# Will this change to a Trainium2 kernel pass its check?

The kernel runs 3 model parts in a row (unet, mamba780, pythia1b) on the 8 cores of one Trainium2 chip. It is written with Tile and Bass and kept as a source tree under src/, which a build step joins into one file. The check builds it, runs it in the instruction-level simulator with the race detector on, and compares the outputs with a reference. The source before the change passes.

## The change

~~~diff
--- a/src/mamba/layer.py
+++ b/src/mamba/layer.py
@@ -1,7 +1,8 @@
 from concourse import mybir
 from src.common.exchange import gather, scatter
-from src.mamba import prep, project, rows, setup, tail
+from src.mamba import mix, prep, project, rows, setup, tail
 from src.mamba.config import CH, GROUP
+WORDS = mybir.dt.int32
 ROWS = "rows"
 def enter(k):
     prep.run(k)
@@ -11,13 +12,14 @@
 def share(k):
     a = k.arena
     tail.partial(k)
-    words = mybir.dt.int32
-    gather(k.tc, [(a["ma.pays"][:, :, :].bitcast(words), a["ma.pay"][:, :].bitcast(words), "R p n -> S p R n", None)])
+    gather(k.tc, [(a["ma.pays"][:, :, :].bitcast(WORDS), a["ma.pay"][:, :].bitcast(WORDS), "R p n -> S p R n", None)])
     prep.wrap(k)
-    tail.finish(k, lambda s: rows.partial(k, s, 0, 12))
+    tail.finish(k, lambda s, part: rows.partial(k, s, 0, 4) if part else mix.rest(k, s))
+def more_rows(k, s, part):
+    rows.partial(k, s, *((4, 7), (7, 12))[part])
 def exchange_rows(k):
-    a = k.arena
-    scatter(k.tc, a["ma.parts"][:, :, :], a["ma.part"][:, :, :, :].rearrange("p s i c -> p (s i c)"), "R p (S x) -> S p R x", stream=ROWS)
+    part, parts = (k.arena[n][:, :, :].bitcast(WORDS) for n in ("ma.part", "ma.parts"))
+    scatter(k.tc, parts, part.rearrange("p s x -> p (s x)"), "R p (S x) -> S p R x", stream=ROWS)
 def finish_rows(k, s):
     rows.finish(k, s, k.vpid)
 def last(k):
--- a/src/mamba/mix.py
+++ b/src/mamba/mix.py
@@ -1,46 +1,86 @@
 from concourse import mybir
+from src.common.pe import group
 from src.common.pe import turn as turn_tiles
-from src.mamba.config import POS, SEG, VAL
-from src.mamba.plan import G_O
+from src.common.arena import F32
+from src.mamba.config import HEADS, IN, POS, SEG, TAIL, VAL
+from src.mamba.plan import G_O, SQUARES
 ALU = mybir.AluOpType
-TURN, SUM = (2, 3), (6, 7, 2)
-def turn(k, s, m, soft, faded, fades):
+ACT = mybir.ActivationFunctionType
+TURN, LAST = (2, 3), 6
+GATE, SUM, SQ = (0, 1), (6, 7, 2), 3
+REST = POS - TAIL
+def turn(k, s, m, soft):
     nc, a = k.nc, k.arena
     T, V, uc, vd, dt, half = nc.tensor, nc.vector, a["ma.uc"], a["ma.vd"], a["ma.dt"], a.half(TURN[m % 2])
     s.act.hold(T, soft[m])
     if m == 2:
         s.dve.hold(T, s.values[0])
-    n = s.pe.up(turn_tiles(T, half, (uc[:, m, 128 * i : 128 * i + 128] for i in range(3)), a["ident"][:, :]))
-    fades(m)
-    s.pe.hold(V, n)
+    s.pe.hold(V, s.pe.up(turn_tiles(T, half, (uc[:, m, 128 * i : 128 * i + 128] for i in range(3)), a["ident"][:, :])))
     heads = lambda ap: ap.rearrange("p i (h e) -> p i h e", e=64)
     step = dt[:, :, 2 * m : 2 * m + 2].unsqueeze(3).to_broadcast([128, 3, 2, 64])
     src = half[:, 0:POS].rearrange("p (i c) -> p i c", i=3)
     s.values.append(s.dve.up(V.tensor_tensor(out=heads(vd[:, :, 128 * m : 128 * m + 128]), in0=heads(src), in1=step, op=ALU.mult)))
-def heads(k, s, m, faded):
+def spans(tail):
+    return [(SEG[i + 1] - TAIL, SEG[i + 1]) if tail else (SEG[i], SEG[i + 1] - TAIL) for i in range(3)]
+def fade(k, s, first, last, tail):
+    a, V = k.arena, k.nc.vector
+    for lo, hi in spans(tail):
+        part = a["ma.fade"][:, first:last, lo:hi]
+        n = s.dve.up(V.tensor_tensor(out=part, in0=part, in1=a["ma.link"][:, lo:hi].unsqueeze(1).to_broadcast([128, last - first, hi - lo]), op=ALU.mult))
+    return n
+def heads(k, s, m, tail):
     a, T = k.arena, k.nc.tensor
-    vd, fade = a["ma.vd"], a["ma.fade"]
-    s.dve.hold(T, max(s.values[m], faded[2 * m + 1]))
+    bank, at = (a.bank[LAST], TAIL * m) if tail else (a.bank[SUM[m]], 0)
     for b in (0, 1):
         head = 2 * m + b
-        for i in range(3):
-            out = a.bank[SUM[m]][64 * b : 64 * b + 64, 128 * i : POS]
-            ins = T.matmul(out, lhsT=vd[:, i, 64 * head : 64 * head + 64], rhs=fade[:, head, SEG[i] : SEG[i + 1]], start=i == 0, stop=i == 2)
-    s.sums.append(s.pe.up(ins))
-def gate(k, s, m, gated):
+        for i, (lo, hi) in enumerate(spans(tail)):
+            out = bank[64 * b : 64 * b + 64, at : at + TAIL] if tail else bank[64 * b : 64 * b + 64, 128 * i : REST]
+            ins = T.matmul(out, lhsT=a["ma.vd"][:, i, 64 * head : 64 * head + 64], rhs=a["ma.fade"][:, head, lo:hi], start=i == 0, stop=i == 2)
+    return s.pe.up(ins), bank[:, at : at + (TAIL if tail else REST)]
+def gate(k, s, m, summed, sums, cols, gated):
     nc, a = k.nc, k.arena
     V, A = nc.vector, nc.scalar
     uc, sg, y, y2, yg, col = (a["ma." + n] for n in ("uc", "sg", "y", "y2", "yg", "col"))
-    s.pe.hold(V, s.sums[m])
-    s.dve.up(V.scalar_tensor_tensor(out=y2[:, m, :], in0=uc[:, m, :], scalar=a["ma.skip"][:, m : m + 1], in1=a.bank[SUM[m]][:, 0:POS], op0=ALU.mult, op1=ALU.add))
+    s.pe.hold(V, summed)
+    s.dve.up(V.scalar_tensor_tensor(out=y2[:, m, cols], in0=uc[:, m, cols], scalar=a["ma.skip"][:, m : m + 1], in1=sums, op0=ALU.mult, op1=ALU.add))
     s.dve.chain(V)
-    s.act.hold(V, gated[m])
-    n = s.dve.up(V.tensor_tensor(out=y[:, m, :], in0=y2[:, m, :], in1=sg[:, m, :], op=ALU.mult))
-    s.dve.hold(A, n)
-    if m < VAL - 1:
-        s.act.up(A.activation(out=y2[:, m, :], in_=y[:, m, :], func=mybir.ActivationFunctionType.Square))
-    else:
-        s.dve.chain(V)
-        s.dve.up(V.tensor_tensor(out=y2[:, m, :], in0=y[:, m, :], in1=y[:, m, :], op=ALU.mult))
-    s.act.up(A.activation(out=yg[:, m, :], in_=y[:, m, :], func=mybir.ActivationFunctionType.Copy, scale=col[:, G_O + m : G_O + m + 1]))
+    s.act.hold(V, gated)
+    s.dve.hold(A, s.dve.up(V.tensor_tensor(out=y[:, m, cols], in0=y2[:, m, cols], in1=sg[:, m, cols], op=ALU.mult)))
+    s.act.up(A.activation(out=y2[:, m, cols], in_=y[:, m, cols], func=ACT.Square))
+    s.act.up(A.activation(out=yg[:, m, cols], in_=y[:, m, cols], func=ACT.Copy, scale=col[:, G_O + m : G_O + m + 1]))
+def rest(k, s):
+    nc, a = k.nc, k.arena
+    T, A, V, h, wz, sg, R, part = nc.tensor, nc.scalar, nc.vector, a["ma.h"], a["ma.wz"], a["ma.sg"], a["ma.R"], a["ma.part"]
+    scaled, gated, made, cols = [], [], [], slice(0, REST)
+    def project(m):
+        if m >= 2:
+            s.dve.hold(T, scaled[m - 2])
+        out = a.bank[GATE[m % 2]][:, 0:REST]
+        s.pe.hold(V, s.pe.up(group(T, out, ((wz[:, c, 128 * m : 128 * m + 128], h[:, c, cols]) for c in range(IN)))))
+        scaled.append(s.dve.up(V.tensor_tensor(out=sg[:, m, cols], in0=out, in1=R[:, cols], op=ALU.mult)))
+        s.dve.hold(A, scaled[m])
+        gated.append(s.act.up(A.activation(out=sg[:, m, cols], in_=sg[:, m, cols], func=ACT.Silu)))
+    for m in range(VAL):
+        faded = fade(k, s, 2 * m, 2 * m + 2, False)
+        project(m)
+        if m == VAL - 1:
+            s.pe.done(wz, h)
+        s.dve.hold(T, faded)
+        made.append(heads(k, s, m, False))
+    for m in range(VAL):
+        gate(k, s, m, *made[m], cols, gated[m])
+    s.act.hold(T)
+    acc = a.bank[SQ]
+    for i in range(3):
+        ins = group(T, acc[:, i : i + 1], ((a["ma.y2"][:, m, 128 * i : 128 * i + 128], a["ones"][:, 0:1]) for m in range(VAL)))
+    s.pe.hold(V, s.pe.up(ins))
+    s.dve.up(V.tensor_copy(out=part[:, :, :].bitcast(F32)[:, :, SQUARES // 2 : SQUARES // 2 + 3], in_=acc[:, 0:3].unsqueeze(1).to_broadcast([128, 8, 3])))
+    tensors = [a["ma." + n] for n in ("uc", "sg", "y", "y2", "yg", "vd", "fade", "link")]
+    s.pe.owns(a["ones"])
+    s.act.owns(a["ma.col"])
+    s.dve.owns(R, a["ma.skip"])
+    for line in (s.pe, s.act, s.dve):
+        line.owns(*tensors[0:5], *(a.bank[b] for b in SUM))
+    s.pe.owns(*tensors[5:7], *(a.bank[b] for b in (*GATE, SQ)))
+    s.dve.owns(*tensors[6:8], *(a.bank[b] for b in (*GATE, SQ)))
 
--- a/src/mamba/plan.py
+++ b/src/mamba/plan.py
@@ -1,6 +1,7 @@
 from src.common.arena import BF16, F32
-from src.mamba.config import IN, MINE, POS, VAL
+from src.mamba.config import GROUP, IN, MINE, POS, VAL
 ROWS = 35
+SQUARES = 3 * GROUP
 G_A, G_O, TAP = 0, 12, 15
 def tap(m, j):
     return TAP + 3 * j + m if m < VAL else TAP + 12 + 2 * j + m - VAL
@@ -20,11 +21,11 @@
         "u", at,
         ("ma.R3", [96, POS], BF16), ("ma.run", [6, POS], F32), ("ma.lo", [6, POS], BF16), ("ma.dtb", [128, 6], F32),
         ("ma.ss", [128, 3, 3], F32), ("ma.rs", [128, 3], F32), ("ma.dt", [128, 3, 6], F32), ("ma.dta", [128, 3, 6], F32), ("ma.d3", [128, 3, 18], BF16), ("ma.nrun", [128, 3, 6], F32),
-        ("ma.res", [128, 12, 24], BF16), ("ma.mid", [128, 12, 24], F32), ("ma.tot", [128, 27], F32), ("xp", [128, 16, 24], BF16),
-        ("ma.pay", [128, 342], BF16), ("ma.pays", [128, 8, 342], BF16),
+        ("ma.res", [128, 12, 24], BF16), ("ma.mid", [128, 12, 24], F32), ("ma.tot", [128, 24], F32), ("ma.rms", [128, 3], F32), ("xp", [128, 16, 24], BF16),
+        ("ma.pay", [128, 336], BF16), ("ma.pays", [128, 8, 336], BF16),
     )
-    a.pack("u", 32768, ("ma.part", [128, 8, 3, 192], BF16), *((f"ma.y1s{i}", [128, 192], BF16) for i in range(3)))
+    a.pack("u", 32768, ("ma.part", [128, 8, SQUARES + 6], BF16), *((f"ma.y1s{i}", [128, 192], BF16) for i in range(3)))
     a.pack("u", 32768, ("ma.half", [128, 4, 576], BF16), ("ma.total", [128, 576], F32))
-    a.pack("w2", 0, ("ma.parts", [128, 8, 576], BF16))
+    a.pack("w2", 0, ("ma.parts", [128, 8, SQUARES + 6], BF16))
     a.pack("u", 32768 + 2560 + 1536 + 1536 + 3072 + 4608 + 2048 + 1568, *((f"ma.y1.{i}", [128, 1536], BF16) for i in range(3)))
 
--- a/src/mamba/project.py
+++ b/src/mamba/project.py
@@ -2,7 +2,7 @@
 from src.common.pe import group
 from src.common.tables import EXP, SILU, SOFTPLUS, preload
 from src.mamba import decay, mix, plan, prep
-from src.mamba.config import GET, IN, POS, PUT, TAPS, VAL
+from src.mamba.config import GET, HEADS, IN, POS, PUT, TAIL, TAPS, VAL
 ALU = mybir.AluOpType
 ACT = mybir.ActivationFunctionType
 PROJ = (0, 1)
@@ -45,9 +45,19 @@
                 src = acc[:, SLOT[m], :]
                 s.dve.hold(A, mixed[m])
             soft[m] = s.act.up(A.activation(out=uc[:, m, :], in_=src, func=ACT.Silu))
-        def gates(m):
-            s.dve.hold(A, zs[m])
-            gated[m] = s.act.up(A.activation(out=sg[:, m, :], in_=sg[:, m, :], func=ACT.Silu))
+        def gates():
+            n, out = len(banks), sg[:, :, POS - TAIL : POS]
+            bank = a.bank[PROJ[n % 2]]
+            s.dve.hold(T, freed[n - 2])
+            for m in range(VAL):
+                ins = group(T, bank[:, TAIL * m : TAIL * m + TAIL], ((wz[:, c, 128 * m : 128 * m + 128], h[:, c, POS - TAIL : POS]) for c in range(IN)))
+            made = s.pe.up(ins)
+            def soften_gates():
+                s.pe.hold(V, made)
+                across = R[:, POS - TAIL : POS].unsqueeze(1).to_broadcast([128, VAL, TAIL])
+                s.dve.hold(A, s.dve.up(V.tensor_tensor(out=out, in0=bank[:, 0 : VAL * TAIL].rearrange("p (m t) -> p m t", t=TAIL), in1=across, op=ALU.mult)))
+                return s.act.up(A.activation(out=out, in_=out, func=ACT.Silu))
+            return soften_gates
         def links():
             s.act.hold(T, soft[GET])
             b0, b1 = a.bank[4], a.bank[5]
@@ -58,13 +68,10 @@
             s.act.up(A.copy(out=link[:, 0:384], in_=b0[:, 0:384]))
             s.act.up(A.copy(out=link[:, 384:768], in_=b1[:, 0:384]))
             return s.act.n
-        def fades(m):
-            for head in (2 * m, 2 * m + 1):
-                faded[head] = s.dve.up(V.tensor_tensor(out=fade[:, head, :], in0=fade[:, head, :], in1=link[:, :], op=ALU.mult))
         def spread(m):
             for head in (2 * m, 2 * m + 1):
                 decay.spread(k, s, head, ready, spent)
-        gated, faded, zs, turned = {}, {}, [], {}
+        turned = {}
         preload(k, SOFTPLUS)
         projected = decay.project(k, s)
         matmuls(wu, 128 * PUT)
@@ -92,36 +99,26 @@
         preload(k, SILU)
         soften(PUT)
         soften(GET)
-        matmuls(wz, 0)
-        matmuls(wz, 128)
+        soften_gates = gates()
         linked = links()
         convolve_pe(1, a.bank[3])
         soften(0)
         soften(1)
         s.act.hold(T, linked)
         convolve_pe(2, a.bank[5])
-        scale(sg[:, 0, :])
-        zs.append(freed[-1])
+        mix.turn(k, s, 0, soft)
+        soften(2)
+        mix.turn(k, s, 1, soft)
+        gated = soften_gates()
         s.act.hold(V, linked)
-        mix.turn(k, s, 0, soft, faded, fades)
-        soften(2)
-        scale(sg[:, 1, :])
-        zs.append(freed[-1])
-        mix.turn(k, s, 1, soft, faded, fades)
-        matmuls(wz, 256)
-        s.pe.done(wz, h)
-        mix.heads(k, s, 0, faded)
-        mix.turn(k, s, 2, soft, faded, fades)
-        mix.heads(k, s, 1, faded)
-        scale(sg[:, 2, :])
-        zs.append(freed[-1])
+        faded = mix.fade(k, s, 0, HEADS, True)
+        mix.turn(k, s, 2, soft)
+        s.dve.hold(T, max(faded, *s.values))
+        made = [mix.heads(k, s, m, True) for m in range(VAL)]
         for m in range(VAL):
-            gates(m)
-        mix.heads(k, s, 2, faded)
-        for m in range(VAL):
-            mix.gate(k, s, m, gated)
+            mix.gate(k, s, m, made[-1][0], made[m][1], slice(POS - TAIL, POS), gated)
         s.dve.owns(up)
-        s.pe.owns(diag, up, a["ma.wdt"], a["ones"], a["ones32"], a["upto"], a["eye"], a["sel"], a["mask"], a["ident"])
+        s.pe.owns(diag, up, wz, h, a["ma.wdt"], a["ones"], a["ones32"], a["upto"], a["eye"], a["sel"], a["mask"], a["ident"])
         s.act.owns(col)
         s.dve.owns(a["ma.na"], a["ma.per"], a["ma.rs"], a["ma.skip"], a["eye"], R, x, link, col)
         s.act.owns(link)
--- a/src/mamba/rows.py
+++ b/src/mamba/rows.py
@@ -1,44 +1,50 @@
 import concourse.bass as bass
 from concourse import mybir
+from src.common.arena import F32
+from src.common.norm import rsqrt
 from src.common.pe import group
-from src.mamba.config import GROUP, VAL
+from src.mamba.config import EPS, GROUP, INNER, VAL
+from src.mamba.plan import SQUARES
 ALU = mybir.AluOpType
-BANKS = (1, 2, 5, 6)
-RING = len(BANKS)
+BANKS = (5, 7)
 def partial(k, s, first, last):
     nc, a = k.nc, k.arena
-    T, A, V, yg, wo, part = nc.tensor, nc.scalar, nc.vector, a["ma.yg"], a["ma.wo"], a["ma.part"]
+    T, A, yg, wo, part = nc.tensor, nc.scalar, a["ma.yg"], a["ma.wo"], a["ma.part"]
     freed = s.rows
     for n in range(first, last):
         at, (i, n) = len(freed), divmod(n, 4)
-        bank = a.bank[BANKS[at % RING]]
-        if at >= RING:
-            line, count = freed[at - RING]
-            line.hold(T, count)
+        bank = a.bank[BANKS[at % 2]]
+        if at >= 2:
+            s.act.hold(T, freed[at - 2])
         terms = ((yg[:, m, 128 * i : 128 * i + 128], wo[:, m, 384 * n : 384 * n + 384]) for m in range(VAL))
-        e, line, copy = (V, s.dve, V.tensor_copy) if at % 2 else (A, s.act, A.copy)
-        s.pe.hold(e, s.pe.up(group(T, bank[:, 0:384], terms)))
-        freed.append((line, line.up(copy(out=part[:, 2 * n : 2 * n + 2, i, :], in_=bank[:, 0:384].rearrange("p (s c) -> p s c", c=GROUP)))))
-        line.owns(bank)
+        s.pe.hold(A, s.pe.up(group(T, bank[:, 0:384], terms)))
+        out = part[:, 2 * n : 2 * n + 2, GROUP * i : GROUP * i + GROUP]
+        freed.append(s.act.up(A.copy(out=out, in_=bank[:, 0:384].rearrange("p (s c) -> p s c", c=GROUP))))
+        s.act.owns(bank)
         s.pe.owns(bank)
-    s.pe.done(yg, wo)
-    for line in (s.act, s.dve):
-        line.done(part)
+    s.pe.owns(yg, wo)
+    s.act.owns(part)
 def finish(k, s, pid):
     nc, a = k.nc, k.arena
-    V, tot, parts, half, total = nc.vector, a["ma.tot"], a["ma.parts"], a["ma.half"], a["ma.total"]
+    V, tot, parts, half, total = nc.vector, a["ma.rms"], a["ma.parts"], a["ma.half"], a["ma.total"]
     up = s.dve.up
-    up(V.tensor_tensor(out=half[:, :, :], in0=parts[:, 0:4, :], in1=parts[:, 4:8, :], op=ALU.add))
+    squares = parts[:, :, :].bitcast(F32)[:, :, SQUARES // 2 : SQUARES // 2 + 3].rearrange("p r c -> p c r")
+    up(V.tensor_reduce(out=tot[:, :], in_=squares, axis=mybir.AxisListType.X, op=ALU.add))
+    s.dve.hold(nc.gpsimd)
+    rsqrt(k, s, tot[:, :], tot[:, :], EPS, 1.0 / INNER)
+    up(V.tensor_tensor(out=half[:, :, :], in0=parts[:, 0:4, 0:SQUARES], in1=parts[:, 4:8, 0:SQUARES], op=ALU.add))
     s.dve.chain(V)
     up(V.tensor_tensor(out=half[:, 0:2, :], in0=half[:, 0:2, :], in1=half[:, 2:4, :], op=ALU.add))
     s.dve.chain(V)
     up(V.tensor_tensor(out=total[:, :], in0=half[:, 0, :], in1=half[:, 1, :], op=ALU.add))
     s.dve.chain(V)
+    s.pool.hold(V)
     for i in range(3):
         y0 = a[f"y0.{i}"]
         up(V.scalar_tensor_tensor(
-            out=a[f"ma.y1s{i}"][:, :], in0=total[:, GROUP * i : GROUP * i + GROUP], scalar=tot[:, 24 + i : 25 + i], in1=y0[:, bass.ds(pid * GROUP, GROUP)], op0=ALU.mult, op1=ALU.add))
+            out=a[f"ma.y1s{i}"][:, :], in0=total[:, GROUP * i : GROUP * i + GROUP], scalar=tot[:, i : i + 1], in1=y0[:, bass.ds(pid * GROUP, GROUP)], op0=ALU.mult, op1=ALU.add))
         s.dve.done(a[f"ma.y1s{i}"])
         s.dve.owns(y0)
     s.dve.owns(tot, parts, half, total)
+    s.pool.owns(tot)
 
--- a/src/mamba/tail.py
+++ b/src/mamba/tail.py
@@ -7,9 +7,8 @@
 ALU = mybir.AluOpType
 PART, SUM = 3, 4
 N = 12 * TAIL
-SQ = TAIL + 3
 def squares(pay):
-    return pay.bitcast(F32)[..., N // 2 : N // 2 + SQ]
+    return pay.bitcast(F32)[..., N // 2 : N // 2 + TAIL]
 def partial(k):
     nc, a = k.nc, k.arena
     T, V, y2, yg, wo, ones, pay = nc.tensor, nc.vector, a["ma.y2"], a["ma.yg"], a["ma.wo"], a["ones"], a["ma.pay"]
@@ -17,13 +16,11 @@
     with k.sections.open("ma.partial") as s:
         tiles = range(VAL)
         group(T, bank[:, N : N + TAIL], ((ones[:, :], y2[:, m, last]) for m in tiles))
-        for i in range(3):
-            group(T, bank[:, N + TAIL + i : N + TAIL + i + 1], ((y2[:, m, 128 * i : 128 * i + 128], ones[:, 0:1]) for m in tiles))
         for n in range(12):
             ins = group(T, bank[:, TAIL * n : TAIL * n + TAIL], ((wo[:, m, 128 * n : 128 * n + 128], yg[:, m, last]) for m in tiles))
         s.pe.hold(V, s.pe.up(ins))
         s.dve.up(V.tensor_copy(out=pay[:, 0:N], in_=bank[:, 0:N]))
-        s.dve.up(V.tensor_copy(out=squares(pay[:, :]), in_=bank[:, N : N + SQ]))
+        s.dve.up(V.tensor_copy(out=squares(pay[:, :]), in_=bank[:, N : N + TAIL]))
         s.dve.done(pay)
         s.pe.owns(y2, yg, wo, ones)
         s.all_own(bank)
@@ -32,7 +29,7 @@
     T, V, pays, tot, xp, res = nc.tensor, nc.vector, a["ma.pays"], a["ma.tot"], a["xp"], a["ma.res"]
     bank = a.bank[SUM]
     with k.sections.open("ma.finish") as s:
-        fill(s)
+        fill(s, 0)
         preload(k, LOGS)
         s.pe.up(group(T, bank[:, 0:N], ((a["ident"][:, :], pays[:, r, 0:N]) for r in range(8))))
         s.dve.up(V.tensor_reduce(out=tot[:, :], in_=squares(pays[:, :, :]).rearrange("p r c -> p c r"), axis=mybir.AxisListType.X, op=ALU.add))
@@ -40,6 +37,7 @@
         rsqrt_act(k, s, tot[:, :], tot[:, :], 1.0 / INNER)
         s.act.hold(V)
         s.pe.hold(V)
+        fill(s, 1)
         sums = bank[:, 0:N].rearrange("p (n t) -> p n t", t=TAIL)
         scale = tot[:, 0:TAIL].unsqueeze(1).to_broadcast([128, 12, TAIL])
         mid = a["ma.mid"]
--- a/src/pythia/plan.py
+++ b/src/pythia/plan.py
@@ -28,6 +28,6 @@
         ("py.pT", [128, B], BF16), ("py.dg", [B, B], BF16), ("py.t", small, F32), ("py.mix", small, BF16), ("py.pre", [128, UP, B], F32), ("py.hid", [128, UP, B], BF16),
         ("py.xb", [128, IN, B], F32), ("py.part", [128, IN, B], BF16), ("py.y", [128, IN, B], BF16),
     )
-    a.pack("u", 43136, ("py.all", [128, 8, IN * B], BF16))
+    a.pack("u", 43232, ("py.all", [128, 8, IN * B], BF16))
     a.pack("kv", 0, ("py.rowsout", [B, 2048], BF16))
 
--- a/src/schedule.py
+++ b/src/schedule.py
@@ -1,7 +1,7 @@
 from src.common import consts
 from src.common.exchange import collect
 from src.common.kit import Kit
-from src.common.warm import busy, warm
+from src.common.warm import warm
 from src.mamba import layer as mamba
 from src.mamba import load as mamba_load
 from src.mamba import plan as mamba_plan
@@ -73,10 +73,10 @@
     pythia_load.attention(k, ins, ("w_o",))
     pythia_load.down(k, ins, 1)
     pythia_load.down(k, ins, 2)
+    pythia.enter(k, lambda s, part: mamba.more_rows(k, s, part))
     mamba.exchange_rows(k)
     tc.no_sync_barrier()
     unet.store(k, outs)
-    pythia.enter(k, lambda s, part: busy(k, s, (3, 8)[part]))
     pythia.project(k)
     pythia.attention(k, lambda s: mamba.finish_rows(k, s))
     pythia.outputs(k)
~~~

## Review

The change splits the Mamba mixing into tail columns and the rest, moves more_rows into pythia.enter and repacks several tiles. Question: in which order does src/schedule.py run the sections around the changed lines?

~~~text
$ cat -n src/schedule.py | sed -n '1,80p'
1	from src.common import consts
2	from src.common.exchange import collect
3	from src.common.kit import Kit
4	from src.common.warm import busy, warm
5	from src.mamba import layer as mamba
6	from src.mamba import load as mamba_load
7	from src.mamba import plan as mamba_plan
8	from src.mamba import setup as mamba_setup
9	from src.pythia import layer as pythia
10	from src.pythia import load as pythia_load
11	from src.pythia import plan as pythia_plan
12	from src.pythia import setup as pythia_setup
13	from src.unet import layer as unet
14	from src.unet import load as unet_load
15	from src.unet import plan as unet_plan
16	from src.unet import setup as unet_setup
17	def place(a):
18	    unet_plan.place(a)
19	    mamba_plan.weights(a)
20	    mamba_plan.place(a)
21	    pythia_plan.weights(a)
22	    pythia_plan.place(a)
23	def run(tc, ins, outs):
24	    k = Kit(tc)
25	    a, behind = k.arena, k.stream.behind
26	    place(a)
27	    unet_load.first(k, ins)
28	    consts.build(k)
29	    unet_setup.pads(k)
30	    pythia_setup.blank(k)
31	    unet_load.vectors(k, ins)
32	    consts.scan(k)
33	    consts.select(k)
34	    unet.enter(k)
35	    behind(a["un.ab0"])
36	    unet_load.conv(k, ins, "un.w2", "unet_w_c2")
37	    pythia_load.keys(k, ins, 0)
38	    unet_load.columns(k, ins)
39	    warm(k, "warm1", 10)
40	    unet.conv1(k)
41	    pythia_setup.turn_keys(k, 0)
42	    behind(a["un.ab1"])
43	    unet_load.attention(k, ins)
44	    unet_load.output(k, ins)
45	    mamba_load.vectors(k, ins)
46	    pythia_load.vectors(k, ins)
47	    unet_setup.columns(k)
48	    warm(k, "warm2", 14, 4)
49	    unet.conv2(k)
50	    unet_setup.cut(k)
51	    warm(k, "warm3", 30, 4)
52	    behind(a["un.ab0"])
53	    mamba_load.steps(k, ins)
54	    mamba_load.inputs(k, ins)
55	    mamba_load.outputs(k, ins)
56	    pythia_load.keys(k, ins, 1)
57	    unet.attention(k)
58	    unet.finish(k)
59	    mamba_setup.vectors(k, 5)
60	    pythia_setup.turn_keys(k, 1)
61	    pythia_setup.vectors(k, 3)
62	    warm(k, "warm5", 4)
63	    behind(a["un.y0s3"])
64	    pythia_load.attention(k, ins, ("w_q", "w_k", "w_v"))
65	    pythia_load.up(k, ins)
66	    pythia_load.cache(k, ins)
67	    mamba.enter(k)
68	    mamba.body(k)
69	    pythia_load.down(k, ins, 0)
70	    mamba.share(k)
71	    pythia_setup.receive(k)
72	    behind(a["ma.pay"])
73	    pythia_load.attention(k, ins, ("w_o",))
74	    pythia_load.down(k, ins, 1)
75	    pythia_load.down(k, ins, 2)
76	    mamba.exchange_rows(k)
77	    tc.no_sync_barrier()
78	    unet.store(k, outs)
79	    pythia.enter(k, lambda s, part: busy(k, s, (3, 8)[part]))
80	    pythia.project(k)
~~~

The diff shows new offsets for tiles in src/mamba/plan.py. Question: which regions and offsets do the Mamba tiles occupy, and which of them overlap each other?

~~~text
$ cat -n src/mamba/plan.py | sed -n '1,60p'
1	from src.common.arena import BF16, F32
2	from src.mamba.config import IN, MINE, POS, VAL
3	ROWS = 35
4	G_A, G_O, TAP = 0, 12, 15
5	def tap(m, j):
6	    return TAP + 3 * j + m if m < VAL else TAP + 12 + 2 * j + m - VAL
7	def weights(a):
8	    a.pack("w1", 0, ("ma.wu", [128, IN, MINE + 256], BF16), ("ma.wz", [128, IN, MINE], BF16), ("ma.h", [128, IN, POS], BF16))
9	    a.pack("w2", 0, ("ma.wdt", [128, IN, 6], BF16), ("ma.wo", [128, VAL, 1536], BF16))
10	    a.pack(
11	        "vec", 2560,
12	        ("ma.rows", [ROWS, 128], BF16), ("ma.col", [128, ROWS], F32), ("ma.head", [1, 18], BF16), ("ma.per", [128, 18], F32), ("ma.skip", [128, 3], F32), ("ma.na", [128, 6], F32),
13	    )
14	def place(a):
15	    at = a.pack("u", 32768, ("ma.junk", [128, 1280], BF16), ("ma.dg", [128, 3, 128], F32), ("ma.R", [128, POS], F32), ("ma.x", [128, 2, POS], F32))
16	    at = a.pack("u", at, ("ma.acc", [128, VAL, POS], F32), ("ma.diag", [128, 8, 128], BF16), ("ma.up", [128, 2, POS + 4], BF16))
17	    at = a.pack("u", at, ("ma.uc", [128, VAL + 2, POS], BF16), ("ma.sg", [128, VAL, POS], BF16), ("ma.vd", [128, 3, MINE], BF16), ("ma.link", [128, 768], BF16))
18	    at = a.pack("u", at, ("ma.fade", [128, 6, 768], BF16), ("ma.y", [128, VAL, POS], BF16), ("ma.y2", [128, VAL, POS], BF16), ("ma.yg", [128, VAL, POS], BF16))
19	    a.pack(
20	        "u", at,
21	        ("ma.R3", [96, POS], BF16), ("ma.run", [6, POS], F32), ("ma.lo", [6, POS], BF16), ("ma.dtb", [128, 6], F32),
22	        ("ma.ss", [128, 3, 3], F32), ("ma.rs", [128, 3], F32), ("ma.dt", [128, 3, 6], F32), ("ma.dta", [128, 3, 6], F32), ("ma.d3", [128, 3, 18], BF16), ("ma.nrun", [128, 3, 6], F32),
23	        ("ma.res", [128, 12, 24], BF16), ("ma.mid", [128, 12, 24], F32), ("ma.tot", [128, 27], F32), ("xp", [128, 16, 24], BF16),
24	        ("ma.pay", [128, 342], BF16), ("ma.pays", [128, 8, 342], BF16),
25	    )
26	    a.pack("u", 32768, ("ma.part", [128, 8, 3, 192], BF16), *((f"ma.y1s{i}", [128, 192], BF16) for i in range(3)))
27	    a.pack("u", 32768, ("ma.half", [128, 4, 576], BF16), ("ma.total", [128, 576], F32))
28	    a.pack("w2", 0, ("ma.parts", [128, 8, 576], BF16))
29	    a.pack("u", 32768 + 2560 + 1536 + 1536 + 3072 + 4608 + 2048 + 1568, *((f"ma.y1.{i}", [128, 1536], BF16) for i in range(3)))
~~~

The schedule places mamba.share before pythia_setup.receive and exchange_rows before pythia.enter; plan.py puts ma.part at u 32768 over ma.junk, ma.dg, ma.R, ma.x and ma.acc. The hazards are ma.part over R, the bank reuse, the section counts, and the row order. Question: what do the sections of src/mamba/tail.py hold and own?

~~~text
$ cat -n src/mamba/tail.py | sed -n '1,75p'
1	from concourse import mybir
2	from src.common.arena import F32
3	from src.common.norm import rsqrt_act
4	from src.common.pe import group
5	from src.common.tables import LOGS, preload
6	from src.mamba.config import INNER, POS, TAIL, VAL
7	ALU = mybir.AluOpType
8	PART, SUM = 3, 4
9	N = 12 * TAIL
10	SQ = TAIL + 3
11	def squares(pay):
12	    return pay.bitcast(F32)[..., N // 2 : N // 2 + SQ]
13	def partial(k):
14	    nc, a = k.nc, k.arena
15	    T, V, y2, yg, wo, ones, pay = nc.tensor, nc.vector, a["ma.y2"], a["ma.yg"], a["ma.wo"], a["ones"], a["ma.pay"]
16	    bank, last = a.bank[PART], slice(POS - TAIL, POS)
17	    with k.sections.open("ma.partial") as s:
18	        tiles = range(VAL)
19	        group(T, bank[:, N : N + TAIL], ((ones[:, :], y2[:, m, last]) for m in tiles))
20	        for i in range(3):
21	            group(T, bank[:, N + TAIL + i : N + TAIL + i + 1], ((y2[:, m, 128 * i : 128 * i + 128], ones[:, 0:1]) for m in tiles))
22	        for n in range(12):
23	            ins = group(T, bank[:, TAIL * n : TAIL * n + TAIL], ((wo[:, m, 128 * n : 128 * n + 128], yg[:, m, last]) for m in tiles))
24	        s.pe.hold(V, s.pe.up(ins))
25	        s.dve.up(V.tensor_copy(out=pay[:, 0:N], in_=bank[:, 0:N]))
26	        s.dve.up(V.tensor_copy(out=squares(pay[:, :]), in_=bank[:, N : N + SQ]))
27	        s.dve.done(pay)
28	        s.pe.owns(y2, yg, wo, ones)
29	        s.all_own(bank)
30	def finish(k, fill):
31	    nc, a = k.nc, k.arena
32	    T, V, pays, tot, xp, res = nc.tensor, nc.vector, a["ma.pays"], a["ma.tot"], a["xp"], a["ma.res"]
33	    bank = a.bank[SUM]
34	    with k.sections.open("ma.finish") as s:
35	        fill(s)
36	        preload(k, LOGS)
37	        s.pe.up(group(T, bank[:, 0:N], ((a["ident"][:, :], pays[:, r, 0:N]) for r in range(8))))
38	        s.dve.up(V.tensor_reduce(out=tot[:, :], in_=squares(pays[:, :, :]).rearrange("p r c -> p c r"), axis=mybir.AxisListType.X, op=ALU.add))
39	        s.dve.hold(nc.scalar)
40	        rsqrt_act(k, s, tot[:, :], tot[:, :], 1.0 / INNER)
41	        s.act.hold(V)
42	        s.pe.hold(V)
43	        sums = bank[:, 0:N].rearrange("p (n t) -> p n t", t=TAIL)
44	        scale = tot[:, 0:TAIL].unsqueeze(1).to_broadcast([128, 12, TAIL])
45	        mid = a["ma.mid"]
46	        s.dve.up(V.tensor_tensor(out=mid[:, :, :], in0=sums, in1=scale, op=ALU.mult))
47	        s.dve.chain(V)
48	        s.dve.up(V.tensor_tensor(out=xp[:, 0:12, :], in0=mid[:, :, :], in1=res[:, :, :], op=ALU.add))
49	        s.dve.chain(V)
50	        s.dve.up(V.tensor_copy(out=xp[:, 12:16, :], in_=xp[:, 0:4, :]))
51	        s.dve.done(xp)
52	        s.pe.owns(a["ident"])
53	        s.dve.owns(mid, res)
54	        s.all_own(pays, tot, bank)
~~~

The plan showed the tile order but not how the body waits. Question: in src/mamba/project.py, which banks, counts and orders does the body use before the changed part?

~~~text
$ cat -n src/mamba/project.py | sed -n '1,80p'
1	from concourse import mybir
2	from src.common.pe import group
3	from src.common.tables import EXP, SILU, SOFTPLUS, preload
4	from src.mamba import decay, mix, plan, prep
5	from src.mamba.config import GET, IN, POS, PUT, TAPS, VAL
6	ALU = mybir.AluOpType
7	ACT = mybir.ActivationFunctionType
8	PROJ = (0, 1)
9	SLOT = {PUT: 1, GET: 2, 0: 0}
10	def run(k):
11	    nc, a = k.nc, k.arena
12	    T, A, V, col = nc.tensor, nc.scalar, nc.vector, a["ma.col"]
13	    h, wu, wz, R, x, acc, uc, sg, link, fade, diag, up = (a["ma." + n] for n in ("h", "wu", "wz", "R", "x", "acc", "uc", "sg", "link", "fade", "diag", "up"))
14	    with k.sections.open("ma.project") as s:
15	        banks, freed, mixed, soft, spent = [], [], {}, {}, []
16	        def matmuls(w, at):
17	            n = len(banks)
18	            bank = a.bank[PROJ[n % 2]]
19	            if n >= 2:
20	                s.dve.hold(T, freed[n - 2])
21	            banks.append((bank[:, 0:POS], s.pe.up(group(T, bank[:, 0:POS], ((w[:, c, at : at + 128], h[:, c, :]) for c in range(IN))))))
22	        def scale(out):
23	            bank, n = banks[len(freed)]
24	            s.pe.hold(V, n)
25	            freed.append(s.dve.up(V.tensor_tensor(out=out, in0=bank, in1=R[:, :], op=ALU.mult)))
26	        def convolve(m, scaled=False):
27	            u, out, tap = x[:, len(mixed) % 2, :], acc[:, SLOT[m], :], lambda j: col[:, plan.tap(m, j) : plan.tap(m, j) + 1]
28	            if not scaled:
29	                s.dve.hold(V, list(mixed.values())[-2])
30	                scale(u)
31	            s.dve.hold(V, freed[len(mixed)])
32	            s.dve.up(V.tensor_scalar(out=out, in0=u, scalar1=tap(3), scalar2=None, op0=ALU.mult))
33	            for back in (1, 2, 3):
34	                s.dve.chain(V)
35	                mixed[m] = s.dve.up(V.scalar_tensor_tensor(out=out[:, back:], in0=u[:, 0 : POS - back], scalar=tap(3 - back), in1=out[:, back:], op0=ALU.mult, op1=ALU.add))
36	        def convolve_pe(m, bank):
37	            s.dve.hold(T, freed[2 + m])
38	            at = TAPS * (m - 1)
39	            turned[m] = bank[:, 0:POS], s.pe.up(group(T, bank[:, 0:POS], ((diag[:, at + j, :], up[:, m - 1, j : j + POS]) for j in range(TAPS))))
40	        def soften(m):
41	            if m in turned:
42	                src, n = turned[m]
43	                s.pe.hold(A, n)
44	            else:
45	                src = acc[:, SLOT[m], :]
46	                s.dve.hold(A, mixed[m])
47	            soft[m] = s.act.up(A.activation(out=uc[:, m, :], in_=src, func=ACT.Silu))
48	        def gates(m):
49	            s.dve.hold(A, zs[m])
50	            gated[m] = s.act.up(A.activation(out=sg[:, m, :], in_=sg[:, m, :], func=ACT.Silu))
51	        def links():
52	            s.act.hold(T, soft[GET])
53	            b0, b1 = a.bank[4], a.bank[5]
54	            s.act.hold(T, spent[-1])
55	            for i, out in enumerate((b0[:, 0:POS], b1[:, 0:256], b1[:, 256:384])):
56	                ins = T.matmul(out, lhsT=uc[:, PUT, 128 * i : 128 * i + 128], rhs=uc[:, GET, 128 * i : POS], start=True, stop=True)
57	            s.pe.hold(A, s.pe.up(ins))
58	            s.act.up(A.copy(out=link[:, 0:384], in_=b0[:, 0:384]))
59	            s.act.up(A.copy(out=link[:, 384:768], in_=b1[:, 0:384]))
60	            return s.act.n
61	        def fades(m):
62	            for head in (2 * m, 2 * m + 1):
63	                faded[head] = s.dve.up(V.tensor_tensor(out=fade[:, head, :], in0=fade[:, head, :], in1=link[:, :], op=ALU.mult))
64	        def spread(m):
65	            for head in (2 * m, 2 * m + 1):
66	                decay.spread(k, s, head, ready, spent)
67	        gated, faded, zs, turned = {}, {}, [], {}
68	        preload(k, SOFTPLUS)
69	        projected = decay.project(k, s)
70	        matmuls(wu, 128 * PUT)
71	        keep = prep.scale(k, s)
72	        ready = decay.steps(k, s, projected)
73	        preload(k, EXP)
74	        split = decay.turn(k, s, decay.sums(k, s, ready))
75	        matmuls(wu, 128 * GET)
76	        keep()
77	        scale(x[:, 0, :])
78	        ready = split()
79	        convolve(PUT, True)
80	        scale(x[:, 1, :])
~~~

The earlier lines did not show how the lines of a section count. Question: where do the files of src/common define the section and its hold, up, owns, done and chain?

~~~text
$ grep -rnE '^(class|    def|def|        def|[A-Z_, ]+ = )' src/common
src/common/norm.py:2:ALU = mybir.AluOpType
src/common/norm.py:3:ACT = mybir.ActivationFunctionType
src/common/norm.py:4:def rsqrt(k, s, out, src, eps, scale=None):
src/common/norm.py:5:    P = k.nc.gpsimd
src/common/norm.py:13:def rsqrt_act(k, s, out, src, scale):
src/common/warm.py:1:def warm(k, name, count, bank=7):
src/common/warm.py:4:def busy(k, s, count, bank=7):
src/common/kit.py:5:class Kit:
src/common/kit.py:6:    def __init__(self, tc):
src/common/arena.py:4:SIZE = {BF16: 2, F32: 4}
src/common/arena.py:5:ZONES = {}
src/common/arena.py:19:TOTAL = _cursor
src/common/arena.py:20:BANKS = 8
src/common/arena.py:21:def bytes_of(shape, dtype):
src/common/arena.py:26:class Arena:
src/common/arena.py:27:    def __init__(self, nc):
src/common/arena.py:32:    def pack(self, zone, start, *rows):
src/common/arena.py:40:    def __getitem__(self, name):
src/common/arena.py:42:    def half(self, i):
src/common/stream.py:2:RING = 8
src/common/stream.py:3:class Stream:
src/common/stream.py:4:    def __init__(self, tc):
src/common/stream.py:7:    def behind(self, tensor):
src/common/stream.py:9:    def _begin(self):
src/common/stream.py:14:    def load(self, name, rows, queue=None):
src/common/stream.py:21:    def group(self, name, rows, queue=None):
src/common/tables.py:1:SILU, EXP, LOGS = "silu_and_others", "exp_and_others", "natural_log_exp_and_others"
src/common/tables.py:2:SOFTPLUS, GELU = "softplus", "gelu_apprx_tanh_and_others"
src/common/tables.py:3:def preload(k, name):
src/common/order.py:2:SETS = 6
src/common/order.py:3:LINES = ("pe", "act", "dve", "pool", "aux")
src/common/order.py:4:def views(tensors):
src/common/order.py:6:class Count:
src/common/order.py:7:    def __init__(self, tc, name):
src/common/order.py:9:    def up(self, ins, by=1):
src/common/order.py:13:    def hold(self, engine, n=None):
src/common/order.py:17:    def owns(self, *tensors):
src/common/order.py:19:    def done(self, *tensors):
src/common/order.py:21:    def chain(self, engine):
src/common/order.py:23:class Section:
(67 lines in all)
~~~

tail.py showed finish calling its filler before preload, and project.py showed banks 0, 1, 4, 5 in use and held by counts. The grep pointed to src/common/order.py, lines 6 to 23. Question: how do Count and Section wait, increment and reuse semaphores?

~~~text
$ cat -n src/common/order.py | sed -n '1,80p'
1	from contextlib import contextmanager
2	SETS = 6
3	LINES = ("pe", "act", "dve", "pool", "aux")
4	def views(tensors):
5	    return [t[:] for t in {t.name: t for t in tensors}.values()]
6	class Count:
7	    def __init__(self, tc, name):
8	        self.sem, self.n, self.tensors, self.early = tc.alloc_semaphore(name), 0, [], {}
9	    def up(self, ins, by=1):
10	        ins.then_inc(self.sem, by)
11	        self.n += by
12	        return self.n
13	    def hold(self, engine, n=None):
14	        n = self.n if n is None else n
15	        if n > 0:
16	            engine.wait_ge(self.sem, n)
17	    def owns(self, *tensors):
18	        self.tensors += tensors
19	    def done(self, *tensors):
20	        self.early.setdefault(self.n, []).extend(tensors)
21	    def chain(self, engine):
22	        self.hold(engine)
23	class Section:
24	    def __init__(self, counts):
25	        for c in counts:
26	            c.n, c.tensors, c.early = 0, [], {}
27	        self.pe, self.act, self.dve, self.pool, self.aux = counts
28	        self.rows, self.values, self.sums = [], [], []
29	    def all_own(self, *tensors):
30	        for c in (self.pe, self.act, self.dve, self.pool, self.aux):
31	            if c.n:
32	                c.owns(*tensors)
33	class Sections:
34	    def __init__(self, tc):
35	        self.tc, self.turn = tc, 0
36	        self.sets = [[Count(tc, f"{line}{i}") for line in LINES] for i in range(SETS)]
37	    @contextmanager
38	    def open(self, name):
39	        counts = self.sets[self.turn % SETS]
40	        self.turn += 1
41	        done, s, nc = {}, Section(counts), self.tc.nc
42	        with self.tc.tile_critical(name=name, done=done):
43	            yield s
44	            for c, engine in zip(counts, (nc.tensor, nc.scalar, nc.vector, nc.gpsimd)):
45	                if c.n in c.early and c.tensors:
46	                    c.hold(engine)
47	                    c.up(engine.nop())
48	            for c in counts:
49	                for n, tensors in sorted({**c.early, **({c.n: c.early.get(c.n, []) + c.tensors} if c.n else {})}.items()):
50	                    done[(c.sem, n)] = views(tensors)
~~~

The grep gave norm.py line 4 as rsqrt with the GpSimd engine. Question: which waits and increments does rsqrt make around the write of ma.rms that the changed rows.finish reads?

~~~text
$ cat -n src/common/norm.py | sed -n '1,30p'
1	from concourse import mybir
2	ALU = mybir.AluOpType
3	ACT = mybir.ActivationFunctionType
4	def rsqrt(k, s, out, src, eps, scale=None):
5	    P = k.nc.gpsimd
6	    n, w = out.shape[0], out.free_size()
7	    first, op = (0.0, ALU.max) if scale is None else (scale, ALU.mult)
8	    s.pool.up(P.tensor_scalar(out=out, in0=src, scalar1=first, scalar2=eps, op0=op, op1=ALU.add))
9	    s.pool.chain(P)
10	    power = k.arena["power"]
11	    s.pool.owns(power)
12	    return s.pool.up(P.tensor_tensor(out=out, in0=out, in1=power[0:n, 0:w], op=ALU.pow))
13	def rsqrt_act(k, s, out, src, scale):
14	    A, eps = k.nc.scalar, k.arena["eps5"]
15	    s.act.up(A.activation(out=out, in_=src, func=ACT.Ln, bias=eps[0 : out.shape[0], :], scale=scale))
16	    s.act.chain(A)
17	    s.act.owns(eps)
18	    return s.act.up(A.activation(out=out, in_=out, func=ACT.Exp, scale=-0.5))
~~~

The earlier part of project.py ended at line 80, just after the convolution of PUT. Question: what order, banks, and freed indices does the rest of the unchanged body have, and what does it hand over at the end?

~~~text
$ cat -n src/mamba/project.py | sed -n '80,130p'
80	        scale(x[:, 1, :])
81	        matmuls(wu, 0)
82	        spread(0)
83	        convolve(GET, True)
84	        matmuls(wu, 128)
85	        spread(1)
86	        convolve(0)
87	        matmuls(wu, 256)
88	        s.pe.done(wu)
89	        spread(2)
90	        scale(up[:, 0, 3 : 3 + POS])
91	        scale(up[:, 1, 3 : 3 + POS])
92	        preload(k, SILU)
93	        soften(PUT)
94	        soften(GET)
95	        matmuls(wz, 0)
96	        matmuls(wz, 128)
97	        linked = links()
98	        convolve_pe(1, a.bank[3])
99	        soften(0)
100	        soften(1)
101	        s.act.hold(T, linked)
102	        convolve_pe(2, a.bank[5])
103	        scale(sg[:, 0, :])
104	        zs.append(freed[-1])
105	        s.act.hold(V, linked)
106	        mix.turn(k, s, 0, soft, faded, fades)
107	        soften(2)
108	        scale(sg[:, 1, :])
109	        zs.append(freed[-1])
110	        mix.turn(k, s, 1, soft, faded, fades)
111	        matmuls(wz, 256)
112	        s.pe.done(wz, h)
113	        mix.heads(k, s, 0, faded)
114	        mix.turn(k, s, 2, soft, faded, fades)
115	        mix.heads(k, s, 1, faded)
116	        scale(sg[:, 2, :])
117	        zs.append(freed[-1])
118	        for m in range(VAL):
119	            gates(m)
120	        mix.heads(k, s, 2, faded)
121	        for m in range(VAL):
122	            mix.gate(k, s, m, gated)
123	        s.dve.owns(up)
124	        s.pe.owns(diag, up, a["ma.wdt"], a["ones"], a["ones32"], a["upto"], a["eye"], a["sel"], a["mask"], a["ident"])
125	        s.act.owns(col)
126	        s.dve.owns(a["ma.na"], a["ma.per"], a["ma.rs"], a["ma.skip"], a["eye"], R, x, link, col)
127	        s.act.owns(link)
128	        s.all_own(acc, uc, sg, fade, *(a["ma." + n] for n in ("dt", "dta", "d3", "dg", "nrun", "R3", "run", "lo", "vd", "y", "y2", "yg")), *a.bank)
~~~

The grep listing did not show the filler interface of the next layer. Question: what do all lines of src/pythia/layer.py say, above all where enter passes its filler?

~~~text
$ grep -rnE . src/pythia/layer.py
1:from src.pythia import attend, finish, mlp, norm, qkv
2:def enter(k, fill):
3:    norm.run(k, fill)
4:def project(k):
5:    qkv.run(k)
6:    norm.residual(k)
7:def attention(k, aside):
8:    attend.run(k, lambda s, part: mlp.hidden(k, s, part), aside)
9:def outputs(k):
10:    mlp.outputs(k)
11:def last(k):
12:    every, part = k.arena["py.all"], k.arena["py.part"]
13:    return every[:, :, :], part[:, :, :].rearrange("p n b -> p (n b)"), lambda r: every[:, r, :]
14:def store(k, outs):
15:    finish.run(k)
16:    k.nc.scalar.dma_start(out=outs[2][:, :], in_=k.arena["py.rowsout"][:, :])
~~~

layer.py showed norm.run receiving the filler, but not where it calls it. Body ends before pythia_load.down 0, while the changed mix.rest reads ma.wz and ma.h later, in w1. Question: which Pythia tiles lie in w1, w2 and u, and at what offsets?

~~~text
$ cat -n src/pythia/plan.py | sed -n '1,40p'
1	from src.common.arena import BF16, F32
2	from src.pythia.config import B, DOWN, HEAD, IN, PART, PAST, UP
3	VECTORS = (("g_a", IN), ("b_a", IN), ("g_m", IN), ("b_m", IN), ("b_o", IN), ("b_down", IN), ("b_up", UP), ("b_q", PART), ("b_k", PART), ("b_v", PART))
4	ROWS = sum(n for _, n in VECTORS)
5	def at(name):
6	    first = 0
7	    for n, rows in VECTORS:
8	        if n == name:
9	            return first, first + rows
10	        first += rows
11	def weights(a):
12	    a.pack("w3", 0, *((f"py.{n}", [128, IN, HEAD], BF16) for n in ("wq", "wk", "wv")), ("py.wo", [128, PART, 2048], BF16))
13	    a.pack("kv", 0, ("py.keys", [128, PART, B, PAST], BF16), ("py.v", [128, B, HEAD], BF16))
14	    a.pack("w3", 0, *((f"py.raw{i}", [128, B // 2, HEAD], BF16) for i in (0, 1)))
15	    a.pack("u", 0, ("py.wup", [128, IN, 1024], BF16))
16	    a.pack("w1", 0, *((f"py.wdown{i}", [128, DOWN[i + 1] - DOWN[i], 2048], BF16) for i in range(3)))
17	    a.pack(
18	        "vec", 3200,
19	        ("py.rows", [ROWS, 128], BF16), ("py.col", [128, ROWS], F32), ("py.turn", [128, 2], BF16), ("py.bq", [128, PART], F32),
20	    )
21	def place(a):
22	    small = [128, PART, B]
23	    a.pack(
24	        "u", 59456,
25	        ("py.x2", [128, 12, B], BF16), ("py.mean", [128, B], F32), ("py.var", [128, B], F32), ("py.c", [128, IN, B], F32), ("py.cm", [128, IN, B], F32),
26	        ("py.ha", [128, IN, B], BF16), ("py.hm", [128, IN, B], BF16), ("py.q", small, BF16), ("py.k", small, BF16), ("py.vn", small, F32), ("py.kq", small, F32),
27	        ("py.sT", [128, B], F32), ("py.nm", [B, 1], F32), ("py.tot", [B, 1], F32), ("py.e", [B, PAST + 1], F32), ("py.p", [B, PAST + 1], BF16),
28	        ("py.pT", [128, B], BF16), ("py.dg", [B, B], BF16), ("py.t", small, F32), ("py.mix", small, BF16), ("py.pre", [128, UP, B], F32), ("py.hid", [128, UP, B], BF16),
29	        ("py.xb", [128, IN, B], F32), ("py.part", [128, IN, B], BF16), ("py.y", [128, IN, B], BF16),
30	    )
31	    a.pack("u", 43136, ("py.all", [128, 8, IN * B], BF16))
32	    a.pack("kv", 0, ("py.rowsout", [B, 2048], BF16))
~~~

plan.py puts py.wdown0 at w1 0, where ma.wu also starts, with its size set by DOWN, which those lines do not show. Question: what are DOWN, B and IN, where is a filler called, and which lines define scatter's remote writes?

~~~text
$ grep -rnE 'DOWN.*= |^B\b.*= |^IN\b.*= |^POS\b.*= |^(TAIL|SEG|HEADS)\b.*= |fill\(|def (scatter|gather|collect|_send|exchange)|stream=|remote|sendrecv|wait_ge|BANK.* = |\.bank\[[^]]*\]$' src
src/mamba/config.py:1:POS, CH, INNER = 384, 1536, 3072
src/mamba/config.py:3:IN = CH // 128
src/mamba/config.py:4:HEADS, HEAD = 6, 64
src/mamba/config.py:10:TAIL = 24
src/mamba/config.py:11:SEG = (0, 384, 640, 768)
src/mamba/tail.py:33:    bank = a.bank[SUM]
src/mamba/tail.py:35:        fill(s)
src/mamba/layer.py:18:def exchange_rows(k):
src/mamba/layer.py:20:    scatter(k.tc, a["ma.parts"][:, :, :], a["ma.part"][:, :, :, :].rearrange("p s i c -> p (s i c)"), "R p (S x) -> S p R x", stream=ROWS)
src/mamba/decay.py:35:    T, V, d3, upto, nrun, col = nc.tensor, nc.vector, a["ma.d3"], a["upto"], a["ma.nrun"], a.bank[COL]
src/mamba/decay.py:44:    T, V, R3, row = nc.tensor, nc.vector, a["ma.R3"], a.bank[ROW]
src/mamba/project.py:53:            b0, b1 = a.bank[4], a.bank[5]
src/mamba/rows.py:6:BANKS = (1, 2, 5, 6)
src/pythia/norm.py:13:    bank = a.bank[SUMS]
src/pythia/norm.py:20:        fill(s, 0)
src/pythia/norm.py:30:        fill(s, 1)
src/pythia/config.py:1:B, CH, PAST = 24, 2048, 128
src/pythia/config.py:2:IN = CH // 128
src/pythia/config.py:8:DOWN = (0, 3, 6, 8)
src/pythia/mlp.py:12:    bank = a.bank[HID]
src/pythia/mlp.py:31:    bank = a.bank[OUT]
src/pythia/mlp.py:35:                piece = max(i for i in range(3) if DOWN[i] <= t)
src/pythia/attend.py:27:        fill(s, 0)
src/pythia/attend.py:45:        fill(s, 1)
src/pythia/attend.py:46:        fill(s, 2)
src/common/arena.py:20:BANKS = 8
src/common/order.py:16:            engine.wait_ge(self.sem, n)
src/common/exchange.py:6:def gather(tc, *parts, stream=None, many=False):
src/common/exchange.py:8:    with tc.collective(replica_groups=GROUPS, shared_outs=[send[0] for send in sends], sems=len(parts) + many, stream=stream) as cc:
src/common/exchange.py:11:            sum(cc.remote_dma_broadcast_einops(dst, src, remote_sem=sem, repeat=pattern, sizes=sizes, local_sem=own) for dst, src, pattern, sizes in part)
src/common/exchange.py:18:            cc.wait_inc(own, len(sends) * tc.nc.gpsimd.remote_dma_broadcast_local_sem_inc, acquire_for_writing=[send[1] for send in sends], block_collective=True)
src/common/exchange.py:19:def scatter(tc, dst, src, pattern, stream=None):
src/common/exchange.py:20:    with tc.collective(replica_groups=GROUPS, shared_outs=[dst], sems=1, stream=stream) as cc:
src/common/exchange.py:21:        n = cc.remote_dma_broadcast_einops(dst, src, remote_sem=cc.sems[0], rearrange=pattern)
src/common/exchange.py:23:def collect(tc, *parts):
src/common/exchange.py:24:    with tc.collective(replica_groups=GROUPS, shared_outs=[p[0] for p in parts], sems=len(parts), stream="to core 0", alternate_barrier_sems=True) as cc:
src/common/exchange.py:32:                    cc.remote_dma(place(rank), source, remote_sem=sem, pid=to.peer_pid, routing_id=to.peer_routing_id, dma_engine_mask=to.peer_dma_mask)
src/unet/norm.py:34:        gain, bias, ab, mix = a[f"un.g{which}"], a[f"un.b{which}"], a[f"un.ab{self.n}"], a.bank[MIX]
src/unet/config.py:1:POS, CH, TILES = 512, 1280, 4
src/unet/qkv.py:54:        s, acc = self.s, self.k.arena.bank[REST]
~~~

more_rows now runs inside the norm section of Pythia on banks 5 and 7. Question: which banks, counts and engine waits does src/pythia/norm.py use around the filler?

~~~text
$ cat -n src/pythia/norm.py | sed -n '1,70p'
1	from concourse import mybir
2	from src.common.norm import rsqrt_act
3	from src.common.pe import group
4	from src.common.tables import LOGS, preload
5	from src.pythia.config import B, CH, IN
6	from src.pythia.plan import at
7	ALU = mybir.AluOpType
8	SUMS = 6
9	def run(k, fill):
10	    nc, a = k.nc, k.arena
11	    T, A, V, P, xp, ones, col = nc.tensor, nc.scalar, nc.vector, nc.gpsimd, a["xp"], a["ones"], a["py.col"]
12	    x2, mean, var, c, cm, ha, hm, xb = (a["py." + n] for n in ("x2", "mean", "var", "c", "cm", "ha", "hm", "xb"))
13	    bank = a.bank[SUMS]
14	    over = lambda n: col[:, at(n)[0] : at(n)[1]].unsqueeze(2).to_broadcast([128, IN, B])
15	    each = lambda t: t[:, :].unsqueeze(1).to_broadcast([128, IN, B])
16	    with k.sections.open("py.norm") as s:
17	        preload(k, LOGS)
18	        up = s.dve.up
19	        s.pe.hold(V, s.pe.up(group(T, bank[:, 0:B], ((ones[:, :], xp[:, t, :]) for t in range(IN)))))
20	        fill(s, 0)
21	        up(V.tensor_scalar_mul(mean[:, :], bank[:, 0:B], 1.0 / CH))
22	        s.dve.chain(V)
23	        up(V.tensor_tensor(out=c[:, :, :], in0=xp[:, :, :], in1=each(mean), op=ALU.subtract))
24	        s.dve.chain(V)
25	        up(V.tensor_tensor(out=x2[:, :, :], in0=c[:, 0:12, :], in1=c[:, 0:12, :], op=ALU.mult))
26	        s.dve.hold(T)
27	        s.pe.hold(A, s.pe.up(group(T, bank[:, B : 2 * B], ((ones[:, :], x2[:, t % 12, :]) for t in range(IN)))))
28	        rsqrt_act(k, s, var[:, :], bank[:, B : 2 * B], 1.0 / CH)
29	        scaled = s.act.n
30	        fill(s, 1)
31	        s.dve.hold(P)
32	        s.pool.up(P.tensor_tensor(out=cm[:, :, :], in0=c[:, :, :], in1=over("g_m"), op=ALU.mult))
33	        up(V.tensor_tensor(out=xb[:, :, :], in0=c[:, :, :], in1=over("g_a"), op=ALU.mult))
34	        for e, line, t, n, out in ((V, s.dve, xb, "b_a", ha), (P, s.pool, cm, "b_m", hm)):
35	            line.chain(e)
36	            s.act.hold(e, scaled)
37	            line.up(e.tensor_tensor(out=t[:, :, :], in0=t[:, :, :], in1=each(var), op=ALU.mult))
38	            line.chain(e)
39	            line.up(e.tensor_tensor(out=out[:, :, :], in0=t[:, :, :], in1=over(n), op=ALU.add))
40	            line.done(out)
41	        s.pe.owns(xp, x2, ones, bank)
42	        s.act.owns(var, bank)
43	        s.pool.owns(col, c, cm, var)
44	        s.dve.owns(xp, x2, mean, var, c, xb, col, bank)
45	def residual(k):
46	    nc, a = k.nc, k.arena
47	    P, xb, col = nc.gpsimd, a["py.xb"], a["py.col"]
48	    over = lambda n: col[:, at(n)[0] : at(n)[1]].unsqueeze(2).to_broadcast([128, IN, B])
49	    with k.sections.open("py.residual") as s:
50	        s.pool.up(P.tensor_tensor(out=xb[:, :, :], in0=a["xp"][:, :, :], in1=over("b_o"), op=ALU.add))
51	        s.pool.chain(P)
52	        s.pool.up(P.tensor_tensor(out=xb[:, :, :], in0=xb[:, :, :], in1=over("b_down"), op=ALU.add))
53	        s.pool.owns(xb, a["xp"], col)
~~~

config.py gave DOWN (0, 3, 6, 8) and B 24; norm.py showed the filler after the bank 6 group and after the saved act count. No remaining line shows a lost wait. exchange.py was seen in part, decay.py and attend.py barely and prep.py not at all, so their share stays open. Question: does the check agree?

## Verdict

1. The change finishes 24 tail columns in ma.project, mixes the rest in ma.finish, keeps the first 4 of the 12 row matmul groups there and moves the other 8 into py.norm, and sends row squares with ma.part.
2. ma.wz and ma.h live longer. In w1 ma.wu takes 12*640*2 = 15360 bytes. py.wdown0, loaded before share, takes 3*2048*2 = 12288, below ma.wz. Later pieces meet s.pe.done(wz, h).
3. ma.part ends at 32768 + 8*582*2 = 42080, over ma.R. V copies squares after a PE wait, PE waits for act, and act waited for the scaled reads of R.
4. dve does not own ma.part, but tail.py line 39 makes act wait for dve before act writes and owns it.
5. y1s tiles end at 43232; py.all adds 6144, ending at 49376, below 49696.
6. gates takes bank 1 after freed[3]. Tail sums use bank 6, the rest 6, 7, 2. Rows take 5 and 7 after PE waited for act, and act for the gates. norm.py uses bank 6.
7. norm.py saves the act count before fill 1, and row waits use returned counts, so no wait meets a wrong increment.
8. The rsqrt on Pool is bracketed by dve and pool waits.
9. The open risk that weighs most is the remote write of ma.parts over ma.wo. PE owns ma.wo in py.norm and scatter names ma.parts as shared, so it is likely ordered; attend.py was not read either.

Forecast: passes.

## The check

~~~text
tile_stack_unet_mamba780_pythia1b.py: 45 modules, 1946 lines
Relative error of output 0 in the simulator: 3.826e-03
Relative error of output 1 in the simulator: 5.786e-03
Relative error of output 2 in the simulator: 6.755e-03
1 passed
~~~

## What the pass rests on

The run answered that the changed kernel passes. The diff shows mix.rest reading ma.y2 on PE straight after the last heads, with one act wait between. Question: does the check fail when that wait alone is taken away, and with which message?

In mix.rest the wait s.act.hold(T) before acc makes PE wait until Act has written the Square columns 0 to 359 of ma.y2 for each of the three tiles. PE otherwise comes there straight from the last heads matmul, while V and Act still have to run gate. Without the wait the squares matmul should read ma.y2 before its rest columns are written, so that the check finds unwritten or foreign bytes, or the race detector finds Act's write and PE's read unordered. The same wait also orders the later copy into ma.part.

~~~diff
--- a/src/mamba/mix.py
+++ b/src/mamba/mix.py
@@ -69,7 +69,6 @@
         made.append(heads(k, s, m, False))
     for m in range(VAL):
         gate(k, s, m, *made[m], cols, gated[m])
-    s.act.hold(T)
     acc = a.bank[SQ]
     for i in range(3):
         ins = group(T, acc[:, i : i + 1], ((a["ma.y2"][:, m, 128 * i : 128 * i + 128], a["ones"][:, 0:1]) for m in range(VAL)))
~~~

The check should fail with a bad read: a PE matmul in ma.finish likely reads columns of ma.y2 that are uninitialized or were last written through another tensor. A RaceCondition on ma.y2 is the second possibility.

~~~text
tile_stack_unet_mamba780_pythia1b.py: 45 modules, 1945 lines
E   concourse.bass_interp.WorkerFailure: Worker process crashed during simulation: 1 (exit code 1), 2 (exit code 1), 3 (exit code 1), 4 (exit code 1), 5 (exit code 1), 6 (exit code 1), 7 (exit code 1), 8 (exit code 1)
E   Worker 1 raised RuntimeError: Attempt to read data for sbuf tensor timed_kernel/ma_y2_228 (id: 133) accessed memory that's potentially conflicting with
E     - timed_kernel/un_p_192 (debug: Some(OpDebugInfo(OpDebugInfoData { op_name: None, tensorizer_id: None, filename: Some("tile_stack_unet_mamba780_pythia1b.py"), lineno: Some(75), bass_funcname: Some("common_arena__Arena.pack"), kernel_name: Some("test_tile_stack_unet_mamba780_pythia1b:timed_kernel"), 
E    [len(self.mem_ids) = 204]
E   caused by RuntimeError: in instruction I-2641: OpDebugInfo(OpDebugInfoData { op_name: None, tensorizer_id: None, filename: Some("tile_stack_unet_mamba780_pythia1b.py"), lineno: Some(270), bass_funcname: Some("common_pe__group"), kernel_name: Some("test_tile_stack_unet_mamba780_pythia1b:timed_kernel"), 
E   (The other workers' errors are in this exception's `raised`, and on stderr.)
1 failed
~~~

## Why

In src/mamba/mix.py, rest calls gate, where Act writes the squares of columns 0 to 359 into ma.y2, and PE then multiplies ma.y2 by ones into bank 3. Between them stands s.act.hold(T), a PE wait on the section's act count. With that line alone removed, worker 1 raised at an instruction of the PE helper group, whose read of ma.y2 was potentially conflicting with un.p; with it, the changed kernel passed. The runs isolate this wait only: ma.part over ma.R, the longer use of ma.wz and ma.h, and ma.parts over ma.wo were not tried. The squares matmuls held where they ran in a later section than the writes of ma.y2, which ma.project owned, or behind the act wait in the same section, and failed when that wait was removed.

Read before the verdict: src/schedule.py:1-80, src/mamba/plan.py:1-60, src/mamba/tail.py:1-75, src/mamba/project.py:1-80, src/common/order.py:1-80, src/common/norm.py:1-30, src/mamba/project.py:80-130, src/pythia/plan.py:1-40, src/pythia/norm.py:1-70.
